# Will this change to a Trainium2 kernel pass its check?

The kernel runs 4 model parts in a row (deberta, vae, musicgen, opt350) on the 8 cores of one Trainium2 chip. It is written with Tile and Bass and kept as a source tree under src/, which a build step joins into one file. The check builds it, runs it in the instruction-level simulator with the race detector on, and compares the outputs with a reference. The source before the change passes.

## The change

~~~diff
--- a/src/deberta/attention.py
+++ b/src/deberta/attention.py
@@ -15,7 +15,7 @@
         self.wide, self.narrow = [env.banks("sa"), env.banks("sa")], env.banks("sb")
         self.early, self.late, self.acc = env.banks("t", BF), env.banks("t", BF), env.banks("o")
         self.c = {n: Counter(env.tc, f"att_{n}") for n in ("wide", "narrow", "half", "min", "exp", "early", "late", "copied", "lcopied", "product", "div", "inv", "store")}
-        self.tiles = [kt, v, *self.s, *self.p, *self.pt, *self.m, *self.low, self.inv, *self.wide, self.narrow, self.early, self.late, self.acc, *others]
+        self.tiles = [kt, v, *self.s, *self.p, *self.pt, *self.m, *self.low, self.inv, *self.wide, self.narrow, self.early, self.late, self.acc, env.consts.wide, *others]
     def scores_wide(self, u):
         c, pe, ps = self.c, self.env.nc.tensor, self.wide[u.i % 2]
         c["half"].wait(pe, u.i - 1)
@@ -87,6 +87,11 @@
         c["inv"].mark(dve.reciprocal(self.inv[:, :n], acc[:, :, E]))
         c["inv"].wait(dve, batch.number + 1)
         c["div"].mark(dve.tensor_tensor(out=self.m[batch.number % 2][:, :n, :], in0=acc[:, :, 0:E], in1=self.inv[:, :n].unsqueeze(2).to_broadcast([128, n, E]), op=ALU.mult))
+    def warm(self, n):
+        c, pe, wide = self.c, self.env.nc.tensor, self.env.consts.wide
+        c["min"].wait(pe, self.units)
+        for _ in range(n):
+            pe.matmul(self.wide[0][:, :512], lhsT=wide[:, :128], rhs=wide[:], start=True, stop=True)
     def store(self, batch):
         c, act = self.c, self.env.nc.scalar
         c["early"].wait(act, c["early"].n)
@@ -121,6 +126,8 @@
                     self.scores_narrow(ahead)
                 if behind:
                     self.copy_late(behind)
+                    if not now:
+                        self.warm(2)
                     self.product(behind)
                 if ended:
                     self.store(ended)
@@ -130,6 +137,8 @@
                 if behind and behind.slot == len(behind.batch.units) - 1:
                     ended = behind.batch
                     self.divide(ended, behind.i)
+                if not (now or behind):
+                    self.warm(4)
             early = [(self.c["store"], batches[main - 1].stored, [batches[0].send])]
             keys.update(done(self.c.values(), self.tiles + [batches[-1].send], early))
 class Batch:
--- a/src/deberta/layer.py
+++ b/src/deberta/layer.py
@@ -14,12 +14,14 @@
         inp, self.x, self.w = self.inputs, {}, {}
         inp.identify("act", "vector")
         self.bv, self.heads = inp.value_bias(), inp.head_vectors()
-        for name, i, n in (("", 2, 1), ("v", 3, 1), ("", 4, 2), ("k", 6, 2), ("q", 8, 2), ("", 0, 2)):
+        for name, i, n in (("", 2, 1), ("v", 3, 1), ("", 4, 2), ("k", 6, 2), ("q", 8, 2)):
             self.x |= inp.x_tiles(i, n)
             if name:
                 self.w[name] = inp.head_columns(name)
         inp.identify("sync")
-        self.tables = {n: inp.table(n) for n in "abr"}
+        self.tables = {"a": inp.table("a")}
+        self.x |= inp.x_tiles(0, 2)
+        self.tables |= {n: inp.table(n) for n in "br"}
     def load_rest(self):
         inp = self.inputs
         self.own_main, self.own_rest = inp.own_rows()
@@ -51,11 +53,12 @@
             else:
                 v.add(i - 1)
         k.add(768, 512)
+        inp.negate(self.tables["a"])
         for i in (0, 1):
             transpose_tile(env, xt, i, self.x[i])
             v.add(9 if i == 0 else 0)
+        self.q.rest()
         k.add(0, 256)
-        inp.negate(self.tables["a"])
         self.q.second()
         v.add(1)
         self.kt, self.v = k.t, v.v
@@ -63,7 +66,6 @@
             inp.negate(self.tables[n])
     def attend(self):
         env = self.env
-        self.q.rest()
         send, send_rest = env.arena("d_send"), env.arena("d_send_rest")
         self.mix_main, self.mix_rest = env.arena("d_mix"), env.arena("d_mix_rest")
         x = Exchange(env, [self.mix_main[:], self.mix_rest[:]], sems=2)
--- a/src/deberta/plan.py
+++ b/src/deberta/plan.py
@@ -10,7 +10,7 @@
     Buf("d_vec1", (128,), BF, "d_in", "d_in"),
     Buf("d_vec1T", (2,), F32, "d_in", "d_in"),
     Buf("d_bv", (128,), BF, "d_in", "d_in"),
-    Buf("d_qtmp", (512,), F32, "d_in", "d_att"),
+    Buf("d_qtmp", (512,), F32, "d_in", "d_in", 2),
     Buf("d_neg", (1,), F32, "d_in", "d_att"),
     Buf("d_pick", (2,), F32, "d_in", "d_att"),
     Buf("d_kT", (T,), BF, "d_in", "d_att"),
--- a/src/deberta/project.py
+++ b/src/deberta/project.py
@@ -25,7 +25,7 @@
     def __init__(self, env, w, bias, xt):
         nc = env.nc
         self.env, self.w, self.xt = env, w, xt
-        self.a, self.b, self.t = env.arena("d_qa"), env.arena("d_qb"), env.arena("d_qtmp")
+        self.a, self.b = env.arena("d_qa"), env.arena("d_qb")
         nc.gpsimd.memset(self.a[E:128, :], 0.0)
         nc.gpsimd.memset(self.b[0:E, :], 0.0)
         self.neg, self.pick = env.arena("d_neg"), env.arena("d_pick")
@@ -35,7 +35,7 @@
         out = self.a[0:E, lo : lo + n].rearrange("p (a b) -> p a b", b=128)
         self.env.nc.scalar.activation(out=out, in_=backwards(ps[0:E, :n]), func=ACT.Identity, bias=self.neg[0:E, :], scale=-SCALE)
     def _even(self, ps):
-        t = self.t[E:128, : ps.shape[1]].rearrange("p (a b) -> p a b", b=128)
+        t = self.env.arena("d_qtmp")[E:128, : ps.shape[1]].rearrange("p (a b) -> p a b", b=128)
         self.env.nc.vector.tensor_scalar(out=t, in0=backwards(ps), scalar1=self.pick[E:128, 0:1], scalar2=self.neg[E:128, :], op0=ALU.mult, op1=ALU.add)
         return t
     def _odd(self, ps, t, at):
~~~

## Review

The diff adds warm, which multiplies into self.wide[0] after a wait on the counter min, and adds env.consts.wide to the tiles. Which counters does each score and product step wait on and mark in src/deberta/attention.py, and who reads self.wide[0]?

~~~text
$ cat -n src/deberta/attention.py | sed -n '1,80p'
1	from src.common.consts import EVEN, ODD
2	from src.common.counters import Counter, done
3	from src.common.env import ACT, ALU, BF
4	from src.deberta.config import E, MAIN0, RT, T
5	SPLIT = 4
6	class Unit:
7	    def __init__(self, head, q, bias):
8	        self.head, self.q, self.bias = head, q, bias
9	class Attention:
10	    def __init__(self, env, kt, v, others):
11	        self.env, self.kt, self.v = env, kt, v
12	        new = lambda n: [env.arena(n), env.arena(n)]
13	        self.s, self.p, self.pt, self.m = new("d_s"), new("d_p"), new("d_pT"), new("d_mixn")
14	        self.low, self.inv = new("d_low"), env.arena("d_inv")
15	        self.wide, self.narrow = [env.banks("sa"), env.banks("sa")], env.banks("sb")
16	        self.early, self.late, self.acc = env.banks("t", BF), env.banks("t", BF), env.banks("o")
17	        self.c = {n: Counter(env.tc, f"att_{n}") for n in ("wide", "narrow", "half", "min", "exp", "early", "late", "copied", "lcopied", "product", "div", "inv", "store")}
18	        self.tiles = [kt, v, *self.s, *self.p, *self.pt, *self.m, *self.low, self.inv, *self.wide, self.narrow, self.early, self.late, self.acc, *others]
19	    def scores_wide(self, u):
20	        c, pe, ps = self.c, self.env.nc.tensor, self.wide[u.i % 2]
21	        c["half"].wait(pe, u.i - 1)
22	        for at in (0, 512):
23	            last = pe.matmul(ps[:, at : at + 512], lhsT=u.q, rhs=self.kt[:, at : at + 512], start=True, stop=True)
24	        c["wide"].mark(last)
25	    def scores_narrow(self, u):
26	        c, pe = self.c, self.env.nc.tensor
27	        c["min"].wait(pe, u.i)
28	        c["narrow"].mark(pe.matmul(self.narrow[:, :256], lhsT=u.q, rhs=self.kt[:, 1024:1280], start=True, stop=True))
29	    def minimum(self, u):
30	        c, dve, s, low = self.c, self.env.nc.vector, self.s[u.i % 2], self.low[u.i % 2]
31	        args = dict(scale=1.0, op0=ALU.add, op1=ALU.min)
32	        c["exp"].wait(dve, u.i - 1)
33	        c["wide"].wait(dve, u.i + 1)
34	        first = dve.tensor_tensor_reduce(out=s[:, :1024], in0=self.wide[u.i % 2][:], in1=u.bias[:, :1024], scalar=3.0e38, accum_out=low[:, 0:1], **args)
35	        c["half"].mark(first)
36	        c["narrow"].wait(dve, u.i + 1)
37	        c["half"].wait(dve, u.i + 1)
38	        last = dve.tensor_tensor_reduce(out=s[:, 1024:], in0=self.narrow[:, :256], in1=u.bias[:, 1024:], scalar=low[:, 0:1], accum_out=low[:, 1:2], **args)
39	        c["min"].mark(last)
40	    def weights(self, u):
41	        c, act = self.c, self.env.nc.scalar
42	        c["late"].wait(act, u.i - 1)
43	        c["min"].wait(act, u.i + 1)
44	        c["exp"].mark(act.activation(out=self.p[u.i % 2][:], in_=self.s[u.i % 2][:], func=ACT.Exp, bias=self.low[u.i % 2][:, 1:2], scale=-1.0))
45	    def turn_early(self, u, ended):
46	        c, pe, ident, n = self.c, self.env.nc.tensor, self.env.consts.ident, u.i if u else self.units
47	        c["copied"].wait(pe, n)
48	        c["store"].wait(pe, c["store"].n)
49	        if u:
50	            c["exp"].wait(pe, u.i + 1)
51	            for r in range(SPLIT):
52	                last = pe.transpose(self.early[:, 128 * r : 128 * (r + 1)], self.p[u.i % 2][:, 128 * r : 128 * (r + 1)], ident[:])
53	        if ended:
54	            c["div"].wait(pe, ended.number + 1)
55	            for i, v in enumerate(ended.units):
56	                at = 128 * (SPLIT + i)
57	                last = pe.transpose(self.early[E * v.head : E * (v.head + 1), at : at + 128], self.m[ended.number % 2][:, i, :], ident[:])
58	        c["early"].mark(last)
59	    def turn_late(self, u):
60	        c, pe = self.c, self.env.nc.tensor
61	        c["lcopied"].wait(pe, u.i)
62	        for r in range(SPLIT, RT):
63	            last = pe.transpose(self.late[:, 128 * (r - SPLIT) : 128 * (r - SPLIT + 1)], self.p[u.i % 2][:, 128 * r : 128 * (r + 1)], self.env.consts.ident[:])
64	        c["late"].mark(last)
65	    def copy_early(self, u):
66	        c, dve = self.c, self.env.nc.vector
67	        c["early"].wait(dve, u.i + 1)
68	        c["product"].wait(dve, u.i - 1)
69	        c["copied"].mark(dve.tensor_copy(out=self.pt[u.i % 2][:, : 128 * SPLIT], in_=self.early[:, : 128 * SPLIT]))
70	    def copy_late(self, u):
71	        c, act = self.c, self.env.nc.scalar
72	        c["late"].wait(act, u.i + 1)
73	        c["product"].wait(act, u.i - 1)
74	        c["lcopied"].mark(act.copy(out=self.pt[u.i % 2][:, 128 * SPLIT :], in_=self.late[:, : 128 * (RT - SPLIT)]))
75	    def product(self, u):
76	        c, pe = self.c, self.env.nc.tensor
77	        c["div"].wait(pe, u.batch.number)
78	        c["copied"].wait(pe, u.i + 1)
79	        c["lcopied"].wait(pe, u.i + 1)
80	        for r in range(RT):
~~~

The lines showed min marked after both reduces at line 39, half at 35 for the reads of self.wide, and scores_wide waiting on half. Next, from the attention.py hunks: how is the unit loop ordered, is self.units the total where warm is called, and how does the tile list self.tiles enter the critical section?

~~~text
$ cat -n src/deberta/attention.py | sed -n '80,150p'
80	        for r in range(RT):
81	            last = pe.matmul(self.acc[:, 65 * u.slot : 65 * u.slot + 65], lhsT=self.pt[u.i % 2][:, 128 * r : 128 * (r + 1)], rhs=self.v[:, r, u.head, :], start=r == 0, stop=r == RT - 1)
82	        c["product"].mark(last)
83	    def divide(self, batch, last_unit):
84	        c, dve, n = self.c, self.env.nc.vector, len(batch.units)
85	        c["product"].wait(dve, last_unit + 1)
86	        acc = self.acc[:, : 65 * n].rearrange("p (u c) -> p u c", c=65)
87	        c["inv"].mark(dve.reciprocal(self.inv[:, :n], acc[:, :, E]))
88	        c["inv"].wait(dve, batch.number + 1)
89	        c["div"].mark(dve.tensor_tensor(out=self.m[batch.number % 2][:, :n, :], in0=acc[:, :, 0:E], in1=self.inv[:, :n].unsqueeze(2).to_broadcast([128, n, E]), op=ALU.mult))
90	    def store(self, batch):
91	        c, act = self.c, self.env.nc.scalar
92	        c["early"].wait(act, c["early"].n)
93	        c["copied"].wait(act, c["copied"].n)
94	        for inst in batch.store(self.early[:, 128 * SPLIT :]):
95	            c["store"].mark(inst)
96	        batch.stored = c["store"].n
97	    def run(self, batches, main):
98	        flat, ended = [], None
99	        for number, b in enumerate(batches):
100	            b.number = number
101	            for slot, u in enumerate(b.units):
102	                u.i, u.slot, u.batch = len(flat), slot, b
103	                flat.append(u)
104	        self.units = len(flat)
105	        get = lambda i: flat[i] if 0 <= i < len(flat) else None
106	        keys = {}
107	        with self.env.tc.tile_critical(name="attention", done=keys):
108	            for i in range(-2, len(flat) + 2):
109	                ahead, following, now, behind = get(i + 2), get(i + 1), get(i), get(i - 1)
110	                if now:
111	                    self.weights(now)
112	                if following:
113	                    self.minimum(following)
114	                if ahead:
115	                    self.scores_wide(ahead)
116	                if now or ended:
117	                    self.turn_early(now, ended)
118	                if now:
119	                    self.copy_early(now)
120	                if ahead:
121	                    self.scores_narrow(ahead)
122	                if behind:
123	                    self.copy_late(behind)
124	                    self.product(behind)
125	                if ended:
126	                    self.store(ended)
127	                    ended = None
128	                if now:
129	                    self.turn_late(now)
130	                if behind and behind.slot == len(behind.batch.units) - 1:
131	                    ended = behind.batch
132	                    self.divide(ended, behind.i)
133	            early = [(self.c["store"], batches[main - 1].stored, [batches[0].send])]
134	            keys.update(done(self.c.values(), self.tiles + [batches[-1].send], early))
135	class Batch:
136	    def __init__(self, units, store, send):
137	        self.units, self.store, self.send = units, store, send
138	def forwards(x):
139	    return x.rearrange("p (a b) -> p a b", b=128)[:, :, ::-1]
140	def batches(env, q, tables, send, send_rest):
141	    ta, tb, tr = (tables[n] for n in "abr")
142	    act, col = env.nc.scalar, env.consts.col
143	    def store_a(first):
144	        return lambda ps: [act.copy(out=send[0:E, first : first + 4, :], in_=forwards(ps[0:E, :]))]
145	    def halves(out, src):
146	        return [act.activation(out=out(4 * h), in_=src, func=ACT.Copy, scale=col(mask, E, 128)) for h, mask in ((0, EVEN), (1, ODD))]
147	    def rest_rows(lo, hi, first, n):
148	        return send_rest[lo:hi, first : first + n, :].rearrange("p s t -> p (s t)").rearrange("p (a b) -> p a b", b=128)
149	    def store_b(ps):
150	        return halves(lambda first: send[E:128, first : first + 4, :], forwards(ps[E:128, :]))
~~~

From the layer.py hunks: in which order are table loads, x tiles, q.rest, k.add, negate and q.second issued, and which of them does the change move?

~~~text
$ cat -n src/deberta/layer.py | sed -n '1,80p'
1	from src.common.env import ACT
2	from src.common.exchange import Collect, Exchange
3	from src.deberta.attention import Attention, batches
4	from src.deberta.config import KD, MAIN0, OWN_MAIN, OWN_REST, T
5	from src.deberta.inputs import Inputs
6	from src.deberta.mlp import Main
7	from src.deberta.project import Keys, Queries, Values, transpose_tile
8	from src.deberta.rest import Rest
9	class Layer:
10	    def __init__(self, env):
11	        self.env = env
12	        self.inputs = Inputs(env)
13	    def load_first(self):
14	        inp, self.x, self.w = self.inputs, {}, {}
15	        inp.identify("act", "vector")
16	        self.bv, self.heads = inp.value_bias(), inp.head_vectors()
17	        for name, i, n in (("", 2, 1), ("v", 3, 1), ("", 4, 2), ("k", 6, 2), ("q", 8, 2), ("", 0, 2)):
18	            self.x |= inp.x_tiles(i, n)
19	            if name:
20	                self.w[name] = inp.head_columns(name)
21	        inp.identify("sync")
22	        self.tables = {n: inp.table(n) for n in "abr"}
23	    def load_rest(self):
24	        inp = self.inputs
25	        self.own_main, self.own_rest = inp.own_rows()
26	        self.mlp_w = {"wo": inp.output_weight()}
27	        self.cols, self.vectors = inp.vectors()
28	        self.mlp_w["up"], self.mlp_w["down"] = inp.mlp_weights()
29	    def project(self):
30	        env, inp = self.env, self.inputs
31	        xt = env.arena("d_xT")
32	        for i in (2, 3):
33	            transpose_tile(env, xt, i, self.x[i])
34	        inp.arrange(self.w["v"])
35	        v = Values(env, self.w["v"], self.bv, xt)
36	        v.add(2)
37	        for i in (4, 5):
38	            transpose_tile(env, xt, i, self.x[i])
39	            v.add(i - 1)
40	        self.heads.turn()
41	        inp.arrange(self.w["k"])
42	        k = Keys(env, self.w["k"], self.heads["k"], xt)
43	        self.q = Queries(env, self.w["q"], self.heads["q"], xt)
44	        k.add(256, 512)
45	        v.add(5)
46	        for i in (6, 7, 8, 9):
47	            transpose_tile(env, xt, i, self.x[i])
48	            if i == 6:
49	                inp.arrange(self.w["q"])
50	                self.q.first()
51	            else:
52	                v.add(i - 1)
53	        k.add(768, 512)
54	        for i in (0, 1):
55	            transpose_tile(env, xt, i, self.x[i])
56	            v.add(9 if i == 0 else 0)
57	        k.add(0, 256)
58	        inp.negate(self.tables["a"])
59	        self.q.second()
60	        v.add(1)
61	        self.kt, self.v = k.t, v.v
62	        for n in "br":
63	            inp.negate(self.tables[n])
64	    def attend(self):
65	        env = self.env
66	        self.q.rest()
67	        send, send_rest = env.arena("d_send"), env.arena("d_send_rest")
68	        self.mix_main, self.mix_rest = env.arena("d_mix"), env.arena("d_mix_rest")
69	        x = Exchange(env, [self.mix_main[:], self.mix_rest[:]], sems=2)
70	        self.load_rest()
71	        att = Attention(env, self.kt, self.v, [self.q.a, self.q.b, *self.tables.values(), env.consts.ident, env.consts.rank])
72	        att.run(batches(env, self.q, self.tables, send, send_rest), 3)
73	        x.scatter(self.mix_main[:], send[:].rearrange("p s t -> p (s t)"), 0)
74	        x.scatter(self.mix_rest[:], send_rest[:].rearrange("p s t -> p (s t)"), 1)
75	        x.close()
76	        self.cols.turn()
77	        self.main = Main(env, self.mlp_w, self.cols, self.vectors)
78	        self.rest = Rest(env, self.mlp_w, self.cols)
79	        env.nc.scalar.preload_act_table(ACT.Gelu_apprx_tanh)
80	    def collect(self, rows):
~~~

From the project.py hunks: which methods allocate and use d_qtmp, and what do rest and second read, write and keep, now that d_qtmp is taken afresh in _even instead of once?

~~~text
$ cat -n src/deberta/project.py | sed -n '1,80p'
1	from src.common.consts import EVEN, ODD
2	from src.common.env import ACT, ALU, BF, F32
3	from src.deberta.config import D, E, KD, MAIN0, RT, SCALE, T
4	def transpose_tile(env, xt, i, x):
5	    nc = env.nc
6	    ps = env.banks("t", BF, D)
7	    for k in range(KD):
8	        nc.tensor.transpose(ps[:, 128 * k : 128 * (k + 1)], x[:, 128 * k : 128 * (k + 1)], env.consts.ident[:])
9	    nc.vector.tensor_copy(out=xt[:, :, 128 * i : 128 * (i + 1)], in_=ps[:].rearrange("p (k t) -> p k t", k=KD))
10	def _project(env, w, xt, lo, n):
11	    ps = env.banks("m")
12	    for k in range(KD):
13	        env.nc.tensor.matmul(ps[:, :n], lhsT=w[:, k, 0:128], rhs=xt[:, k, lo : lo + n], start=k == 0, stop=k == KD - 1)
14	    return ps
15	def backwards(x):
16	    return x.rearrange("p (a b) -> p a b", b=128)[:, :, ::-1]
17	class Keys:
18	    def __init__(self, env, w, bias, xt):
19	        self.env, self.w, self.bias, self.xt = env, w, bias, xt
20	        self.t = env.arena("d_kT")
21	    def add(self, lo, n):
22	        ps = _project(self.env, self.w, self.xt, lo, n)
23	        self.env.nc.scalar.activation(out=self.t[:, lo : lo + n], in_=ps[:, :n], func=ACT.Identity, bias=self.bias, scale=1.0)
24	class Queries:
25	    def __init__(self, env, w, bias, xt):
26	        nc = env.nc
27	        self.env, self.w, self.xt = env, w, xt
28	        self.a, self.b, self.t = env.arena("d_qa"), env.arena("d_qb"), env.arena("d_qtmp")
29	        nc.gpsimd.memset(self.a[E:128, :], 0.0)
30	        nc.gpsimd.memset(self.b[0:E, :], 0.0)
31	        self.neg, self.pick = env.arena("d_neg"), env.arena("d_pick")
32	        nc.vector.tensor_scalar_mul(self.neg[:], bias, -SCALE)
33	        nc.vector.tensor_scalar_mul(self.pick[:], env.consts.rank[:, EVEN : ODD + 1], -SCALE)
34	    def _head_a(self, ps, lo, n):
35	        out = self.a[0:E, lo : lo + n].rearrange("p (a b) -> p a b", b=128)
36	        self.env.nc.scalar.activation(out=out, in_=backwards(ps[0:E, :n]), func=ACT.Identity, bias=self.neg[0:E, :], scale=-SCALE)
37	    def _even(self, ps):
38	        t = self.t[E:128, : ps.shape[1]].rearrange("p (a b) -> p a b", b=128)
39	        self.env.nc.vector.tensor_scalar(out=t, in0=backwards(ps), scalar1=self.pick[E:128, 0:1], scalar2=self.neg[E:128, :], op0=ALU.mult, op1=ALU.add)
40	        return t
41	    def _odd(self, ps, t, at):
42	        out = self.b[E:128, at : at + ps.shape[1]].rearrange("p (a b) -> p a b", b=128)
43	        self.env.nc.vector.scalar_tensor_tensor(out=out, in0=backwards(ps), scalar=self.pick[E:128, 1:2], in1=t, op0=ALU.mult, op1=ALU.add)
44	    def first(self):
45	        ps = _project(self.env, self.w, self.xt, MAIN0, 512)
46	        self._head_a(ps, MAIN0, 512)
47	        self.kept = self._even(ps[E:128, :])
48	    def second(self):
49	        ps = _project(self.env, self.w, self.xt, MAIN0 + 512, 512)
50	        self._head_a(ps, MAIN0 + 512, 512)
51	        self._odd(ps[E:128, :], self.kept, 0)
52	    def rest(self):
53	        ps = _project(self.env, self.w, self.xt, 0, 256)
54	        self._head_a(ps, 0, 256)
55	        self._odd(ps[E:128, 128:256], self._even(ps[E:128, 0:128]), 512)
56	class Values:
57	    def __init__(self, env, w, bias, xt):
58	        self.env, self.w, self.bias, self.xt = env, w, bias, xt
59	        self.v = env.arena("d_v")
60	        env.nc.vector.memset(self.v[:, :, :, E : E + 1], 1.0)
61	    def add(self, i):
62	        ps = self.env.banks("m")
63	        for k in range(KD):
64	            self.env.nc.tensor.matmul(ps[:, :128], lhsT=self.xt[:, k, 128 * i : 128 * (i + 1)], rhs=self.w[:, k, 0:128], start=k == 0, stop=k == KD - 1)
65	        pair = lambda x: x.rearrange("p (h e) -> p h e", h=2)
66	        self.env.nc.vector.tensor_add(out=self.v[:, i, :, 0:E], in0=pair(ps[:, :128]), in1=pair(self.bias[:]))
~~~

From the plan.py hunk: which buffers share the d_in to d_att span, and which buffers start after d_in and could be placed over d_qtmp?

~~~text
$ cat -n src/deberta/plan.py | sed -n '1,80p'
1	from src.common.arena import Buf
2	from src.common.env import BF, F32
3	from src.deberta.config import D, KD, KF, OWN_MAIN, OWN_REST, RT, T
4	from src.deberta.inputs import WA, WB, WR
5	BUFFERS = [
6	    Buf("d_x", (2, D), BF, "d_in", "d_in", 6),
7	    Buf("d_xT", (KD, T), BF, "d_in", "d_att"),
8	    *(Buf(f"d_w{n}", (KD, 192), BF, "d_in", "d_in") for n in "kv"),
9	    Buf("d_wq", (KD, 192), BF, "d_in", "d_att"),
10	    Buf("d_vec1", (128,), BF, "d_in", "d_in"),
11	    Buf("d_vec1T", (2,), F32, "d_in", "d_in"),
12	    Buf("d_bv", (128,), BF, "d_in", "d_in"),
13	    Buf("d_qtmp", (512,), F32, "d_in", "d_att"),
14	    Buf("d_neg", (1,), F32, "d_in", "d_att"),
15	    Buf("d_pick", (2,), F32, "d_in", "d_att"),
16	    Buf("d_kT", (T,), BF, "d_in", "d_att"),
17	    Buf("d_qa", (T,), BF, "d_in", "d_att"),
18	    Buf("d_qb", (640,), BF, "d_in", "d_att"),
19	    Buf("d_v", (RT, 2, 65), BF, "d_in", "d_att"),
20	    *(Buf(f"d_bias_{n}", (w,), BF, "d_in", "d_att") for n, w in (("a", WA), ("b", WB), ("r", WR))),
21	    Buf("d_s", (T,), F32, "d_att", "d_att", 2),
22	    Buf("d_p", (T,), BF, "d_att", "d_att", 2),
23	    Buf("d_pT", (T,), BF, "d_att", "d_att", 2),
24	    Buf("d_low", (2,), F32, "d_att", "d_att", 2),
25	    Buf("d_inv", (4,), F32, "d_att", "d_att"),
26	    Buf("d_mixn", (4, 64), BF, "d_att", "d_att", 2),
27	    Buf("d_send", (8, OWN_MAIN), BF, "d_att", "d_att"),
28	    Buf("d_send_rest", (8, OWN_REST), BF, "d_att", "d_att"),
29	    Buf("d_mix", (8, OWN_MAIN), BF, "d_att", "d_mlp"),
30	    Buf("d_mix_rest", (8, OWN_REST), BF, "d_att", "d_mlp"),
31	    Buf("d_own", (D,), BF, "d_in", "d_mlp"),
32	    Buf("d_own_rest", (D,), BF, "d_in", "d_mlp"),
33	    Buf("d_wo", (8, D), BF, "d_in", "d_mlp"),
34	    Buf("d_up", (KD, KF * 128), BF, "d_in", "v2"),
35	    Buf("d_down", (KF, D), BF, "d_in", "v3"),
36	    Buf("d_vec2", (128,), BF, "d_in", "d_att"),
37	    Buf("d_vec2T", (60,), F32, "d_att", "v3"),
38	    Buf("d_rows", (2, D), BF, "d_in", "d_mlp"),
39	    Buf("dm_t", (D,), BF, "d_mlp", "v1"),
40	    Buf("dm_x1T", (KD, OWN_MAIN), BF, "d_mlp", "d_mlp"),
41	    Buf("dm_hid", (KF, OWN_MAIN), BF, "d_mlp", "d_mlp"),
42	    Buf("dm_y", (D,), BF, "v1", "v3"),
43	    *(Buf(f"dr_{n}", (KD, OWN_REST), t, "d_mlp", "v3") for n, t in (("z", F32), ("c", F32), ("w", BF), ("x1T", BF), ("yT", BF))),
44	    Buf("dr_hid", (KF, OWN_REST), BF, "v1", "v3"),
45	    Buf("dr_y", (D,), BF, "v2", "m1"),
46	]
~~~

The loop runs i from -2, so now and behind are both None at i = -2 and i = -1, and the added warm(4) is also reached there, with PE waiting for min to reach self.units (line 104). Where do Counter, done, arena and consts.wide live?

~~~text
$ grep -rnE 'class Counter|def done|def arena|def banks|class Buf|\.wide\b|class Arena|tile_critical|def advance|WINDOW' src
src/deberta/attention.py:15:        self.wide, self.narrow = [env.banks("sa"), env.banks("sa")], env.banks("sb")
src/deberta/attention.py:18:        self.tiles = [kt, v, *self.s, *self.p, *self.pt, *self.m, *self.low, self.inv, *self.wide, self.narrow, self.early, self.late, self.acc, *others]
src/deberta/attention.py:20:        c, pe, ps = self.c, self.env.nc.tensor, self.wide[u.i % 2]
src/deberta/attention.py:34:        first = dve.tensor_tensor_reduce(out=s[:, :1024], in0=self.wide[u.i % 2][:], in1=u.bias[:, :1024], scalar=3.0e38, accum_out=low[:, 0:1], **args)
src/deberta/attention.py:107:        with self.env.tc.tile_critical(name="attention", done=keys):
src/common/arena.py:4:class Buf:
src/common/arena.py:34:class Arena:
src/common/stream.py:13:        with env.tc.tile_critical(name=f"load{self.count}", done={(sem, 16 * len(copies)): list(tiles)}):
src/common/counters.py:1:class Counter:
src/common/counters.py:12:def done(counters, tiles, early=()):
src/common/consts.py:27:        self.wide = new("c_wide")
src/common/consts.py:28:        nc.vector.memset(self.wide[:], 0.0)
src/common/consts.py:47:            env.nc.tensor.matmul(ps[:, :512], lhsT=self.wide[:, :128], rhs=self.wide[:], start=True, stop=True)
src/common/pipeline.py:10:    with env.tc.tile_critical(name=name, done=keys):
~~~

Line 2 of attention.py imports Counter from src.common.counters. What do wait, mark and done do there, in particular for a count larger than the number already marked?

~~~text
$ cat -n src/common/counters.py | sed -n '1,60p'
1	class Counter:
2	    def __init__(self, tc, name):
3	        self.sem, self.n, self.seen = tc.alloc_semaphore(name), 0, {}
4	    def mark(self, inst):
5	        inst.then_inc(self.sem, 1)
6	        self.n += 1
7	        return self.n
8	    def wait(self, engine, n):
9	        if n > self.seen.get(id(engine), 0):
10	            self.seen[id(engine)] = n
11	            engine.wait_ge(self.sem, n)
12	def done(counters, tiles, early=()):
13	    out = {(c.sem, c.n): list(tiles) for c in counters}
14	    for c, n, some in early:
15	        out[(c.sem, n)] = out.get((c.sem, n), []) + list(some)
16	    return out
~~~

Counter.wait (lines 8 to 11) issues wait_ge for n unclamped, so warm(4) at i = -2 blocks PE. From the grep hit src/common/arena.py: how are the two d_qtmp slots of span d_in placed, and may the build fail on memory earlier?

~~~text
$ cat -n src/common/arena.py | sed -n '1,80p'
1	from concourse import mybir
2	from src.common.env import F32
3	ALIGN = 32
4	class Buf:
5	    def __init__(self, name, cols, dtype, first, last, bufs=1):
6	        self.name, self.cols, self.dtype, self.bufs = name, tuple(cols), dtype, bufs
7	        self.first, self.last = first, last
8	        n = mybir.dt.size(dtype)
9	        for c in self.cols:
10	            n *= c
11	        self.slot = -(-n // ALIGN) * ALIGN
12	        self.size = self.slot * bufs
13	def place(bufs, stages, limit):
14	    at = {s: i for i, s in enumerate(stages)}
15	    span = {b.name: (at[b.first], at[b.last]) for b in bufs}
16	    assert len(span) == len(bufs), "two buffers share a name"
17	    order = sorted(bufs, key=lambda b: (-(b.size * (1 + span[b.name][1] - span[b.name][0])), -b.size, b.name))
18	    placed, offsets = [], {}
19	    for b in order:
20	        lo, hi = span[b.name]
21	        busy = sorted((o, o + n) for o, n, l, h in placed if l <= hi and lo <= h)
22	        offset = 0
23	        for a, z in busy:
24	            if a - offset >= b.size:
25	                break
26	            offset = max(offset, z)
27	        assert offset + b.size <= limit, f"no room for {b.name}: {b.size} bytes from {offset}, limit {limit}"
28	        placed.append((offset, b.size, lo, hi))
29	        offsets[b.name] = offset
30	    return offsets
31	def peaks(bufs, stages):
32	    at = {s: i for i, s in enumerate(stages)}
33	    return {s: sum(b.size for b in bufs if at[b.first] <= i <= at[b.last]) for i, s in enumerate(stages)}
34	class Arena:
35	    def __init__(self, env, pool, bufs, stages, limit):
36	        self.pool, self.env = pool, env
37	        self.bufs = {b.name: b for b in bufs}
38	        self.offsets = place(bufs, stages, limit)
39	        self.top = max(self.offsets[b.name] + b.size for b in bufs)
40	    def __call__(self, name):
41	        b = self.bufs[name]
42	        return self.pool.tile([128, *b.cols], b.dtype, name=name, offset=self.offsets[name], bufs=b.bufs)
43	class Banks:
44	    BANK = 2048
45	    def __init__(self, pool, roles):
46	        self.pool, self.roles = pool, roles
47	    def __call__(self, role, dtype=F32, cols=None):
48	        first, width, slots = self.roles[role]
49	        cols = cols or width * self.BANK // mybir.dt.size(dtype)
50	        return self.pool.tile([128, cols], dtype, name=f"ps_{role}", tag=f"ps_{role}", offset=first * self.BANK, bufs=slots)
~~~

The unit count self.units was not shown by the lines so far. From the function batches in src/deberta/attention.py: how many units do the batches hold, so that the wait of warm(4) at i = -2 is above what can be reached?

~~~text
$ cat -n src/deberta/attention.py | sed -n '135,185p'
135	class Batch:
136	    def __init__(self, units, store, send):
137	        self.units, self.store, self.send = units, store, send
138	def forwards(x):
139	    return x.rearrange("p (a b) -> p a b", b=128)[:, :, ::-1]
140	def batches(env, q, tables, send, send_rest):
141	    ta, tb, tr = (tables[n] for n in "abr")
142	    act, col = env.nc.scalar, env.consts.col
143	    def store_a(first):
144	        return lambda ps: [act.copy(out=send[0:E, first : first + 4, :], in_=forwards(ps[0:E, :]))]
145	    def halves(out, src):
146	        return [act.activation(out=out(4 * h), in_=src, func=ACT.Copy, scale=col(mask, E, 128)) for h, mask in ((0, EVEN), (1, ODD))]
147	    def rest_rows(lo, hi, first, n):
148	        return send_rest[lo:hi, first : first + n, :].rearrange("p s t -> p (s t)").rearrange("p (a b) -> p a b", b=128)
149	    def store_b(ps):
150	        return halves(lambda first: send[E:128, first : first + 4, :], forwards(ps[E:128, :]))
151	    def store_rest(ps):
152	        a = act.copy(out=rest_rows(0, E, 0, 8), in_=forwards(ps[0:E, 0:256]))
153	        return [a, *halves(lambda first: rest_rows(E, 128, first, 4), forwards(ps[E:128, 256:384]))]
154	    a = [Unit(0, q.a[:, MAIN0 + 128 * k : MAIN0 + 128 * (k + 1)], ta[:, 896 - 128 * k : 896 - 128 * k + T]) for k in range(8)]
155	    b = [Unit(1, q.b[:, 128 * k : 128 * (k + 1)], tb[:, 384 - 128 * k : 384 - 128 * k + T]) for k in range(4)]
156	    rest = [Unit(0, q.a[:, 128 * k : 128 * (k + 1)], ta[:, 1152 - 128 * k : 1152 - 128 * k + T]) for k in range(2)]
157	    rest.append(Unit(1, q.b[:, 512:640], tr[:, 0:T]))
158	    return [Batch(a[0:4], store_a(0), send), Batch(b, store_b, send), Batch(a[4:8], store_a(4), send), Batch(rest, store_rest, send_rest)]
~~~

The grep placed consts.wide at lines 27 and 28 of src/common/consts.py, with a matmul on it at line 47. What shape and lifetime has c_wide?

~~~text
$ cat -n src/common/consts.py | sed -n '1,60p'
1	import numpy as np
2	import concourse.bass as bass
3	from concourse.masks import make_identity
4	from src.common.arena import Buf
5	from src.common.env import ALU, BF, F32
6	EVEN, ODD, LEFT_OK, RIGHT_OK, FIRST = 0, 1, 2, 3, 4
7	SEL_LEFT, SEL_RIGHT, SEL_OWN = 8, 16, 24
8	WIDTH = 32
9	def rank_table():
10	    t = np.zeros((8, WIDTH), np.float32)
11	    for r in range(8):
12	        t[r, EVEN], t[r, ODD] = float(r % 2 == 0), float(r % 2)
13	        t[r, LEFT_OK], t[r, RIGHT_OK] = float(r > 0), float(r < 7)
14	        t[r, FIRST] = float(r == 0)
15	        if r > 0:
16	            t[r, SEL_LEFT + r - 1] = 1.0
17	        if r < 7:
18	            t[r, SEL_RIGHT + r + 1] = 1.0
19	        t[r, SEL_OWN + r] = 1.0
20	    return t
21	def make_flip(nc, t):
22	    nc.gpsimd.memset(t[:], 0.0)
23	    nc.gpsimd.affine_select(out=t[:], in_=t[:], pattern=[[1, 128]], compare_op=ALU.not_equal, fill=1.0, base=-127, channel_multiplier=1)
24	class Consts:
25	    def __init__(self, env):
26	        nc, new = env.nc, env.arena
27	        self.wide = new("c_wide")
28	        nc.vector.memset(self.wide[:], 0.0)
29	        self.ident, self.identf, self.flip = new("c_ident"), new("c_identf"), new("c_flip")
30	        make_identity(nc, self.ident[:])
31	        make_identity(nc, self.identf[:])
32	        make_flip(nc, self.flip)
33	        self.one, self.ones = new("c_one"), new("c_ones")
34	        self.onesf = new("c_onesf")
35	        nc.gpsimd.memset(self.onesf[:], 1.0)
36	        self.minus_half, self.rank = new("c_half"), new("c_rank")
37	        self.row = new("c_row")
38	        nc.vector.memset(self.row[:], 1.0)
39	        nc.vector.memset(self.one[:], 1.0)
40	        nc.vector.memset(self.ones[:], 1.0)
41	        nc.vector.memset(self.minus_half[:], -0.5)
42	        table = nc.inline_tensor(rank_table(), name="rank_table")
43	        nc.gpsimd.dma_start(out=self.rank[:], in_=table[bass.ds(nc.gpsimd.partition_id(), 1), :].to_broadcast([128, WIDTH]))
44	    def warm(self, env, n):
45	        ps = env.banks("w")
46	        for _ in range(n):
47	            env.nc.tensor.matmul(ps[:, :512], lhsT=self.wide[:, :128], rhs=self.wide[:], start=True, stop=True)
48	    def col(self, i, lo=0, hi=128):
49	        return self.rank[lo:hi, i : i + 1]
50	def buffers(first, last):
51	    sizes = (("ident", 128, BF), ("identf", 128, F32), ("flip", 128, BF), ("one", 1, F32), ("row", 128, BF), ("wide", 512, BF), ("ones", 128, BF), ("onesf", 128, F32), ("half", 1, F32), ("rank", WIDTH, F32))
52	    return [Buf(f"c_{name}", (n,), dtype, first, last) for name, n, dtype in sizes]
~~~

The function place in src/common/arena.py (lines 13 to 30) asserts a limit, batches holds four lists of 4, 4, 4 and 3 units, and consts.wide is 512 columns BF with a span passed in. Which limit, stages, span and widths apply, to decide whether the second d_qtmp slot fits?

~~~text
$ grep -rnE 'Arena\(|buffers\(|STAGES|limit|LIMIT|^(D|E|H|F|KD|KF|T|RT|MAIN0|OWN_MAIN|OWN_REST|WA|WB|WR|WA, .*|[A-Z0-9_, ]+) = ' src
src/opt350/config.py:1:B, D, E, S, FF = 24, 1024, 64, 128, 4096
src/opt350/config.py:2:KD = D // 128
src/opt350/config.py:3:OWN_FF = 512
src/opt350/config.py:4:KF = OWN_FF // 128
src/opt350/config.py:5:EPS = 1e-05
src/opt350/config.py:6:SCALE = 0.125
src/opt350/plan.py:4:BH = 2 * B
src/opt350/plan.py:5:BUFFERS = [
src/opt350/attention.py:3:BH = 2 * B
src/stages.py:1:STAGES = ("d_in", "d_att", "d_mlp", "v1", "v2", "v3", "m1", "m2", "m3", "o1", "o2")
src/main.py:3:PAIRS = ("core_a", "core_b")
src/main.py:4:ALL = ("core_a", "core_b", "hbm")
src/deberta/config.py:1:T, D, E, FF = 1280, 768, 64, 3072
src/deberta/config.py:2:KD, KF, RT = D // 128, FF // 128, T // 128
src/deberta/config.py:3:EPS = 1e-05
src/deberta/config.py:4:SCALE = 0.125
src/deberta/config.py:5:MAIN0, MAIN, REST = 256, 1024, 256
src/deberta/config.py:6:OWN_MAIN, OWN_REST = 128, 32
src/deberta/config.py:7:BIAS_W = 2559
src/deberta/inputs.py:5:WA, WB, WR = 2432, 1664, 1280
src/deberta/mlp.py:6:HALVES = (slice(0, 384), slice(384, 768))
src/deberta/mlp.py:7:PER = 4
src/deberta/plan.py:5:BUFFERS = [
src/deberta/rest.py:5:N = OWN_REST
src/deberta/attention.py:5:SPLIT = 4
src/musicgen/config.py:1:T, D, DM, E, FF = 128, 1024, 768, 64, 4096
src/musicgen/config.py:2:KD, KM = D // 128, DM // 128
src/musicgen/config.py:3:OWN_D, OWN_FF = 128, 512
src/musicgen/config.py:4:KF = OWN_FF // 128
src/musicgen/config.py:5:EPS = 1e-05
src/musicgen/config.py:6:SCALE = 0.125
src/musicgen/config.py:7:MASKED = 1.0e30
src/musicgen/layer.py:11:NEXT = 24
src/musicgen/layer.py:12:HALVES = (slice(0, 512), slice(512, 1024))
src/musicgen/plan.py:4:BUFFERS = [
src/vae/config.py:1:T, C, GROUPS = 1024, 512, 32
src/vae/config.py:2:KC = C // 128
src/vae/config.py:3:OWN = 128
src/vae/config.py:4:EPS = 1e-06
src/vae/config.py:5:SCALE = 0.044194174
(74 lines in all)
~~~

Which other Buf entries in src have a span that covers stage d_in, and so compete with the larger d_qtmp for room?

~~~text
$ grep -rnE 'Buf\(.*(d_in|first|last)|"d_in"|roles|"sa"' src
src/opt350/plan.py:26:    Buf("o_last", (128,), F32, "o1", "o1"),
src/stages.py:1:STAGES = ("d_in", "d_att", "d_mlp", "v1", "v2", "v3", "m1", "m2", "m3", "o1", "o2")
src/deberta/plan.py:6:    Buf("d_x", (2, D), BF, "d_in", "d_in", 6),
src/deberta/plan.py:7:    Buf("d_xT", (KD, T), BF, "d_in", "d_att"),
src/deberta/plan.py:8:    *(Buf(f"d_w{n}", (KD, 192), BF, "d_in", "d_in") for n in "kv"),
src/deberta/plan.py:9:    Buf("d_wq", (KD, 192), BF, "d_in", "d_att"),
src/deberta/plan.py:10:    Buf("d_vec1", (128,), BF, "d_in", "d_in"),
src/deberta/plan.py:11:    Buf("d_vec1T", (2,), F32, "d_in", "d_in"),
src/deberta/plan.py:12:    Buf("d_bv", (128,), BF, "d_in", "d_in"),
src/deberta/plan.py:13:    Buf("d_qtmp", (512,), F32, "d_in", "d_att"),
src/deberta/plan.py:14:    Buf("d_neg", (1,), F32, "d_in", "d_att"),
src/deberta/plan.py:15:    Buf("d_pick", (2,), F32, "d_in", "d_att"),
src/deberta/plan.py:16:    Buf("d_kT", (T,), BF, "d_in", "d_att"),
src/deberta/plan.py:17:    Buf("d_qa", (T,), BF, "d_in", "d_att"),
src/deberta/plan.py:18:    Buf("d_qb", (640,), BF, "d_in", "d_att"),
src/deberta/plan.py:19:    Buf("d_v", (RT, 2, 65), BF, "d_in", "d_att"),
src/deberta/plan.py:20:    *(Buf(f"d_bias_{n}", (w,), BF, "d_in", "d_att") for n, w in (("a", WA), ("b", WB), ("r", WR))),
src/deberta/plan.py:25:    Buf("d_inv", (4,), F32, "d_att", "d_att"),
src/deberta/plan.py:31:    Buf("d_own", (D,), BF, "d_in", "d_mlp"),
src/deberta/plan.py:32:    Buf("d_own_rest", (D,), BF, "d_in", "d_mlp"),
src/deberta/plan.py:33:    Buf("d_wo", (8, D), BF, "d_in", "d_mlp"),
src/deberta/plan.py:34:    Buf("d_up", (KD, KF * 128), BF, "d_in", "v2"),
src/deberta/plan.py:35:    Buf("d_down", (KF, D), BF, "d_in", "v3"),
src/deberta/plan.py:36:    Buf("d_vec2", (128,), BF, "d_in", "d_att"),
src/deberta/plan.py:38:    Buf("d_rows", (2, D), BF, "d_in", "d_mlp"),
src/deberta/attention.py:15:        self.wide, self.narrow = [env.banks("sa"), env.banks("sa")], env.banks("sb")
src/vae/plan.py:12:    Buf("v_first", (KC,), F32, "d_mlp", "v3"),
src/schedule.py:23:    "sa": (4, 2, 2),
src/common/arena.py:45:    def __init__(self, pool, roles):
src/common/arena.py:46:        self.pool, self.roles = pool, roles
src/common/arena.py:48:        first, width, slots = self.roles[role]
src/common/consts.py:52:    return [Buf(f"c_{name}", (n,), dtype, first, last) for name, n, dtype in sizes]
~~~

The printed lines did not show the arena limit; the 74-line list was cut. They did show that no other plan names d_in and that d_qtmp grows by one 2048-byte slot (512 F32). Does the check stop at the PE wait that warm(4) places at i = -2?

## Verdict

1. The change moves table loads, negate(a) and q.rest(), gives d_qtmp two slots in d_in, and adds warm to the attention loop.
2. d_qtmp: first() keeps its slot in self.kept (project.py:47) until second() reads it (line 51). rest() now runs between them and takes a slot of its own through bufs=2 (arena.py:42). Its input, columns 0 to 256 of xT, follows both transposes in layer.py:54-56. Closed on these lines, except for how Tile retires slots, which was not read.
3. Memory: one more 2048-byte slot in d_in. The limit was not read; open, but likely fits.
4. self.wide[0]: warm waits for min to reach self.units, after every read of self.wide at attention.py:34. The last warm(4) has no mark of its own; this release was not worked through and stays open.
5. PE order, the heaviest risk: the loop starts at i = -2 (line 108), and get returns None for negative indices (line 105). At i = -2 and i = -1 both now and behind are None, so "not (now or behind)" calls warm(4) there too, not just after the end. Counter.wait emits wait_ge unclamped (counters.py:8-11). With 4+4+4+3 = 15 units (lines 154-158), PE waits for min >= 15 after scores_wide and scores_narrow of unit 0 alone. DVE can mark min once; minimum of unit 1 needs wide >= 2 (line 33), from a matmul queued on PE behind that wait. Neither can proceed: deadlock.

Forecast: deadlock.

## The check

~~~text
tile_stack_deberta_vae_musicgen_opt350.py: 39 modules, 1950 lines
E   concourse.bass_interp.DeadlockException: Deadlock detected!
Core 0 deadlocked waiting for Sem139 (att_store), sem=0 is_ge 4 in I-20788
Core 0 deadlocked waiting for Sem130 (att_min), sem=1 is_ge 15 in I-538
Core 0 deadlocked waiting for Sem127 (att_wide), sem=1 is_ge 2 in I-556
Core 0 deadlocked waiting for Sem130 (att_min), sem=1 is_ge 2 in I-20784
Core 0 deadlocked waiting for Sem125 (collective_0_88), sem=0 is_ge 16 in I-1229
(cores stuck: [0, 1, 2, 3, 4, 5, 6, 7]; every core's waits and its program are in check.log)
1 failed
~~~

## Finding the cause

The run stopped with att_min at 1 and a wait for 15 on it, and att_wide at 1 with a wait for 2. The grep named src/schedule.py line 23 for bank role sa. Which roles share those banks, and which span does c_wide get?

~~~text
$ cat -n src/schedule.py | sed -n '1,70p'
1	from concourse.bass import MemoryType
2	from src.common.arena import Arena, Banks
3	from src.common.consts import Consts, buffers
4	from src.common.stream import Stream
5	from src.common.weave import Filler
6	from src.deberta import layer as deberta
7	from src.deberta.config import MAIN0, T
8	from src.deberta.plan import BUFFERS as DEBERTA
9	from src.musicgen import layer as musicgen
10	from src.musicgen.plan import BUFFERS as MUSICGEN
11	from src.opt350 import layer as opt350
12	from src.opt350.plan import BUFFERS as OPT350
13	from src.stages import STAGES
14	from src.vae import layer as vae
15	from src.vae.config import HALO, KC, OWN
16	from src.vae.plan import BUFFERS as VAE
17	SMALL_SLOTS = 4
18	ARENA_BYTES = 188 * 1024
19	ROLES = {
20	    "t": (0, 1, 2),
21	    "o": (2, 1, 1),
22	    "sb": (3, 1, 1),
23	    "sa": (4, 2, 2),
24	    "a": (2, 1, 2),
25	    "g": (2, 1, 1),
26	    "r": (3, 1, 1),
27	    "m": (4, 1, 4),
28	    "w": (4, 1, 4),
29	}
30	def run_all(env):
31	    tc = env.tc
32	    with (
33	        tc.tile_pool(name="small", bufs=SMALL_SLOTS) as small,
34	        tc.tile_pool(name="arena", bufs=1) as arena,
35	        tc.tile_pool(name="banks", bufs=1, space=MemoryType.PSUM) as banks,
36	        tc.manual_schedule(),
37	    ):
38	        env.small_pool = small
39	        env.arena = Arena(env, arena, [*buffers(STAGES[0], STAGES[-1]), *DEBERTA, *VAE, *MUSICGEN, *OPT350], STAGES, ARENA_BYTES)
40	        env.banks = Banks(banks, ROLES)
41	        stages(env)
42	def stages(env):
43	    d, v, m, o = deberta.Layer(env), vae.Layer(env), musicgen.Layer(env), opt350.Layer(env)
44	    env.stream = Stream(env)
45	    d.load_first()
46	    env.consts = Consts(env)
47	    env.consts.warm(env, 8)
48	    hold = env.stream.hold
49	    d.project()
50	    d.attend()
51	    hold(d.mix_main[:])
52	    v.w.convs()
53	    v.w.projections()
54	    m.weights.outputs()
55	    d.main.attention_output(d.mix_main, d.own_main)
56	    v.prepare()
57	    d.main.up()
58	    rest = Filler(env.tc)
59	    rest.add(d.rest.attention_output(d.mix_rest, d.own_rest))
60	    d.main.down(rest.step)
61	    rest.drain()
62	    v.w.turn()
63	    v.share_first(d.main.t, d.cols["g_m"], d.cols["b_m"])
64	    rest.add(d.rest.mlp())
65	    d.main.result(v.xh[:, :, HALO : HALO + OWN], KC)
66	    rest.step(2)
67	    hold(v.got[:8])
68	    m.weights.source()
69	    v.first(rest.step)
70	    rest.step(2)
~~~

The messages name instructions I-538, I-556 and I-20784 for the waits on att_min and att_wide. Which engines hold these waits in check.log, and what stands next to them?

~~~text
$ grep -rnE 'I-538\b|I-556\b|I-20784\b|I-20788\b' check.log
19: Core 0 deadlocked waiting for Sem139 (att_store), sem=0 is_ge 4 in instruction I-20788
20: Core 0 deadlocked waiting for Sem130 (att_min), sem=1 is_ge 15 in instruction I-538
21: Core 0 deadlocked waiting for Sem127 (att_wide), sem=1 is_ge 2 in instruction I-556
22: Core 0 deadlocked waiting for Sem130 (att_min), sem=1 is_ge 2 in instruction I-20784
70: I-539:  PE Matmult no_sync_deps=[I-538] out=[dt.float32@ps_sa_526_set:[[1024, 128], [1, 512]]] in=[dt.bfloat16@c_wide_185_set:[[512, 128], [1, 512]], dt.bfloat16@c_wide_185_set:[[512, 128], [1, 128]]] start_tensor_calc=True stop_tensor_calc=True tile_size=(128, 128) tile_position=(0, 0)  layer=timed_kernel
82: I-557: DVE TENSOR_TENSOR_REDUCE_ADD_MIN no_sync_deps=[I-556] wait:S[load_1]>=64 out=[dt.float32@d_s_516_set:[[1280, 128], [1, 1024]], dt.float32@d_low_524_set:[[2, 128], [1, 1]]] in=[dt.float32@ps_sa_527_set:[[1024, 128], [1, 1024]], dt.bfloat16@d_bias_a_165_set+768:[[2432, 128], [1, 1024]], 30000000000000000000000
105: I-579: ACT Activation no_sync_deps=[I-20784] wait:S[DVE_88]>=36 out=[dt.bfloat16@d_p_518_set:[[1280, 128], [1, 1280]]] in=[dt.float32@d_s_516_set:[[1280, 128], [1, 1280]], dt.float32@d_low_524_set+1:[[2, 128], [1, 1]], -1, 0] func=ActivationFunctionType.Exp  update:S[att_exp]++1 layer=timed_kernel
2189: Core 6 deadlocked waiting for Sem139 (att_store), sem=0 is_ge 4 in instruction I-20788
2190: Core 6 deadlocked waiting for Sem130 (att_min), sem=1 is_ge 15 in instruction I-538
2191: Core 6 deadlocked waiting for Sem127 (att_wide), sem=1 is_ge 2 in instruction I-556
2192: Core 6 deadlocked waiting for Sem130 (att_min), sem=1 is_ge 2 in instruction I-20784
2240: I-539:  PE Matmult no_sync_deps=[I-538] out=[dt.float32@ps_sa_526_set:[[1024, 128], [1, 512]]] in=[dt.bfloat16@c_wide_185_set:[[512, 128], [1, 512]], dt.bfloat16@c_wide_185_set:[[512, 128], [1, 128]]] start_tensor_calc=True stop_tensor_calc=True tile_size=(128, 128) tile_position=(0, 0)  layer=timed_kernel
2252: I-557: DVE TENSOR_TENSOR_REDUCE_ADD_MIN no_sync_deps=[I-556] wait:S[load_1]>=64 out=[dt.float32@d_s_516_set:[[1280, 128], [1, 1024]], dt.float32@d_low_524_set:[[2, 128], [1, 1]]] in=[dt.float32@ps_sa_527_set:[[1024, 128], [1, 1024]], dt.bfloat16@d_bias_a_165_set+768:[[2432, 128], [1, 1024]], 300000000000000000000
2275: I-579: ACT Activation no_sync_deps=[I-20784] wait:S[DVE_88]>=36 out=[dt.bfloat16@d_p_518_set:[[1280, 128], [1, 1280]]] in=[dt.float32@d_s_516_set:[[1280, 128], [1, 1280]], dt.float32@d_low_524_set+1:[[2, 128], [1, 1]], -1, 0] func=ActivationFunctionType.Exp  update:S[att_exp]++1 layer=timed_kernel
2482: Core 1 deadlocked waiting for Sem139 (att_store), sem=0 is_ge 4 in instruction I-20788
2483: Core 1 deadlocked waiting for Sem130 (att_min), sem=1 is_ge 15 in instruction I-538
2484: Core 1 deadlocked waiting for Sem127 (att_wide), sem=1 is_ge 2 in instruction I-556
2485: Core 1 deadlocked waiting for Sem130 (att_min), sem=1 is_ge 2 in instruction I-20784
[cut]
~~~

warm(4) leaves no mark on its last matmul, so the release of self.wide[0] through done at attention.py line 143 is not tied to it. Which other callers of banks in src use roles, and so may follow on these banks?

~~~text
$ grep -rnE 'banks\(' src
src/opt350/layer.py:32:        nc, ps = self.env.nc, self.env.banks("a")
src/opt350/layer.py:39:        first, ps = ps is None, self.env.banks("a") if ps is None else ps
src/opt350/layer.py:77:        ps = env.banks("t", BF, D)
src/opt350/attention.py:8:        ps = env.banks("t", BF, 8 * S)
src/opt350/attention.py:29:    ps = env.banks("m")
src/opt350/attention.py:36:    s = env.banks("a")
src/opt350/attention.py:48:    tp = env.banks("a")
src/opt350/attention.py:52:    o = env.banks("m")
src/opt350/attention.py:57:    pl = env.banks("a")
src/deberta/mlp.py:16:            ps = self.env.banks("a")
src/deberta/mlp.py:53:        pipeline(env, "up", groups, [env.banks("m") for _ in range(4)], [w, x, self.hid, self.cols.t])
src/deberta/mlp.py:62:        ps = env.banks("t", BF, D)
src/deberta/project.py:6:    ps = env.banks("t", BF, D)
src/deberta/project.py:11:    ps = env.banks("m")
src/deberta/project.py:62:        ps = self.env.banks("m")
src/deberta/rest.py:27:        w, ident, ps = self.w["wo"], self.env.consts.ident, self.env.banks("m")
src/deberta/rest.py:40:            ps = env.banks("m")
src/deberta/rest.py:47:        ps = env.banks("r")
src/deberta/rest.py:56:        ps = env.banks("t", BF, D)
src/deberta/attention.py:15:        self.wide, self.narrow = [env.banks("sa"), env.banks("sa")], env.banks("sb")
src/deberta/attention.py:16:        self.early, self.late, self.acc = env.banks("t", BF), env.banks("t", BF), env.banks("o")
src/musicgen/layer.py:60:        banks = [env.banks("a") for _ in HALVES]
src/musicgen/layer.py:98:        self.hid, sums = self.buf("hid"), env.banks("g")
src/musicgen/layer.py:112:        pipeline(env, "m_up", groups, [env.banks("m"), env.banks("m")], [self.w["up"], ht, self.hid])
src/vae/layer.py:37:        ps = env.banks("t", BF, 4 * KC)
src/vae/layer.py:101:        ps = env.banks("t", BF, C)
src/vae/layer.py:107:        ps = env.banks("t", BF, C)
src/vae/groups.py:25:        ps = env.banks("g")
src/vae/groups.py:38:        ps = env.banks("g")
src/vae/conv.py:3:    banks = [env.banks("m") for _ in range(KC)]
src/vae/attention.py:27:        ps = env.banks("t", BF, C)
src/vae/attention.py:39:        ps = env.banks("m")
src/vae/attention.py:51:    nc, ident, pt, o = env.nc, env.consts.ident, env.arena("v_pT"), env.banks("g")
src/vae/attention.py:53:        ps = env.banks("t", BF, 512)
src/vae/attention.py:66:        ps = env.banks("t", BF, 256)
src/vae/weights.py:25:            ps = env.banks("t", BF, C)
src/common/products.py:4:    ps = env.banks("t", BF, n * rows)
src/common/products.py:10:    ps = ps if ps is not None else env.banks("m")[:, :n]
src/common/products.py:15:    ps = ps if ps is not None else env.banks("m")[:n, : cols.stop - cols.start]
src/common/products.py:20:    ps = env.banks("m")[:, :cols]
(49 lines in all)
~~~

schedule.py gives c_wide all stages (line 39) and roles sa, m and w the banks from 4 on, with 188 KiB of arena; check.log shows I-539, a PE matmul on c_wide, with the wait I-538 in its no_sync_deps. In src/deberta/inputs.py, what do identify, x_tiles, table and negate do for the reordered loads?

~~~text
$ cat -n src/deberta/inputs.py | sed -n '1,80p'
1	import concourse.bass as bass
2	from src.common.env import ACT
3	from src.common.stream import Columns
4	from src.deberta.config import BIAS_W, D, E, KD, KF, MAIN0, OWN_MAIN, OWN_REST
5	WA, WB, WR = 2432, 1664, 1280
6	class Ids:
7	    def __init__(self, engine):
8	        self.pid = engine.partition_id()
9	        self.g, self.half = self.pid // 2, self.pid % 2
10	        self.head_a, self.head_b = self.g * 3 + self.half * 2, self.g * 3 + 1
11	class Inputs:
12	    def __init__(self, env):
13	        self.env, self.nc, self.queue = env, env.nc, env.nc.scalar
14	    def x_tiles(self, i, n=1):
15	        t = self.env.arena("d_x")
16	        src = self.env.ins["deberta_x"][128 * i : 128 * (i + n), :].rearrange("(a p) d -> p a d", p=128)
17	        self.env.stream.load([t], [(t[:, :n, :], src)])
18	        return {i + j: t[:, j, :] for j in range(n)}
19	    def identify(self, *engines):
20	        for name in engines:
21	            setattr(self, name, Ids({"sync": self.nc.sync, "act": self.queue, "vector": self.nc.vector}[name]))
22	    def head_columns(self, name):
23	        src = self.env.ins[f"deberta_w_{name}"].rearrange("(k p) n -> p k n", p=128)
24	        t = self.env.arena(f"d_w{name}")
25	        self.env.stream.load([t], [(t[:], src)])
26	        return t
27	    def arrange(self, t):
28	        self.nc.vector.tensor_copy(out=t[:, :, 0:E], in_=t[:, :, bass.ds(self.vector.half * 128, E)])
29	    def head_vectors(self):
30	        c = Columns(self.env, "d_vec1", 2)
31	        for n in "kq":
32	            b = self.env.ins[f"deberta_b_{n}"]
33	            c.add_halves(n, b[bass.ds(self.act.half * 128, E)], b[E : 2 * E])
34	        c.load(self.queue)
35	        return c
36	    def value_bias(self):
37	        b = self.env.ins["deberta_b_v"]
38	        t = self.env.arena("d_bv")
39	        halves = (b[bass.ds(self.act.half * 128, E)], b[E : 2 * E])
40	        self.env.stream.load([t], [(t[:, E * i : E * (i + 1)], h.unsqueeze(0).to_broadcast([128, E])) for i, h in enumerate(halves)], self.queue)
41	        return t
42	    def table(self, name):
43	        bias, ids = self.env.ins["deberta_pos_bias"].flatten(), self.sync
44	        head, shift, width = {
45	            "a": (ids.head_a, 0, WA), "b": (ids.head_b, 512 - ids.half * 512, WB), "r": (ids.head_b, 1152 - ids.half * 128, WR),
46	        }[name]
47	        at = bias[bass.ds(head * BIAS_W + shift, 1)]
48	        t = self.env.arena(f"d_bias_{name}")
49	        self.env.stream.load([t], [(t[:], bass.AP(at.tensor, at.offset, [[1, 128], [1, width]]))])
50	        return t
51	    def negate(self, t):
52	        self.nc.scalar.activation(out=t[:], in_=t[:], func=ACT.Copy, scale=-1.0)
53	    def own_rows(self):
54	        x = self.env.ins["deberta_x"]
55	        main, rest = self.env.arena("d_own"), self.env.arena("d_own_rest")
56	        self.env.stream.load([main, rest], [
57	            (main[:], x[bass.ds(self.sync.pid * OWN_MAIN + MAIN0, OWN_MAIN), :]),
58	            (rest[:OWN_REST, :], x[bass.ds(self.sync.pid * OWN_REST, OWN_REST), :]),
59	        ])
60	        return main, rest
61	    def output_weight(self):
62	        t = self.env.arena("d_wo")
63	        heads = self.env.ins["deberta_w_o"].rearrange("(g h e) n -> e g h n", g=4, h=3)
64	        at = t[:].rearrange("p (g q) n -> p g q n", q=2)
65	        copies = []
66	        for q in range(2):
67	            copies += [(at[0:E, :, q, :], heads[:, :, 2 * q, :]), (at[E:128, :, q, :], heads[:, :, 1, :])]
68	        self.env.stream.load([t], copies)
69	        return t
70	    def vectors(self):
71	        env, ins = self.env, self.env.ins
72	        c, rows = Columns(env, "d_vec2", 60), env.arena("d_rows")
73	        for n in ("b_up", "g_a", "b_a", "g_m", "b_m", "b_o", "b_down"):
74	            c.add(n, ins[f"deberta_{n}"])
75	        c.load()
76	        env.stream.load([rows], [(rows[0:1, i, :], ins[f"deberta_{n}"].unsqueeze(0)) for i, n in enumerate(("b_o", "b_down"))])
77	        return c, rows
78	    def mlp_weights(self):
79	        up, down = self.env.arena("d_up"), self.env.arena("d_down")
80	        src = self.env.ins["deberta_w_up"].rearrange("(k p) n -> p k n", p=128)
~~~

inputs.py showed that identify makes per-engine ids, x_tiles and table each start a stream load into a tile, and negate is an ACT activation; nothing there relates to the waits that hung. Does the kernel pass once warm(4) is limited to the iteration after the last unit?

The message names att_min at 1 with a wait for 15 in I-538 (in check.log it is in the no_sync_deps of I-539, a PE matmul of warm that writes ps_sa), and att_wide at 1 with a wait for 2 on DVE in I-556. In run, i starts at -2, and get(i) and get(i - 1) are None for i = -2 and i = -1 as well as at the end. The added test "if not (now or behind)" therefore calls warm(4) at i = -2, when PE has issued the scores of unit 0 alone. PE then waits for all 15 minima (4 + 4 + 4 + 3 units). The scores of unit 1, which minimum of unit 1 needs on DVE through att_wide >= 2, stand behind that wait on PE, so neither engine can go on.

~~~diff
--- a/src/deberta/attention.py
+++ b/src/deberta/attention.py
@@ -137,7 +137,7 @@
                 if behind and behind.slot == len(behind.batch.units) - 1:
                     ended = behind.batch
                     self.divide(ended, behind.i)
-                if not (now or behind):
+                if i > len(flat):
                     self.warm(4)
             early = [(self.c["store"], batches[main - 1].stored, [batches[0].send])]
             keys.update(done(self.c.values(), self.tiles + [batches[-1].send], early))
~~~

The check likely passes: warm(4) then runs once, at i = len(flat) + 1, after every minimum has been issued ahead of it, and the other added warm(2) stays at i = len(flat). One point left open is the unmarked last matmul of warm(4), which may still conflict with a later user of the sa banks.

~~~text
tile_stack_deberta_vae_musicgen_opt350.py: 39 modules, 1950 lines
Relative error of output 0 in the simulator: 3.900e-03
Relative error of output 1 in the simulator: 4.738e-03
Relative error of output 2 in the simulator: 5.710e-03
Relative error of output 3 in the simulator: 1.147e-02
1 passed
~~~

## Why

In src/deberta/attention.py, the loop of run starts at i = -2, where get returns None for both now and behind, so the added test "not (now or behind)" called warm(4) there as well as after the last unit. Of the scores, PE had then issued those of unit 0 alone, and warm made it wait for att_min >= 15. On DVE, the minimum of unit 1 waits for att_wide >= 2; the scores of unit 1, which bring that mark, stood behind PE's wait. The run stopped with both counters at 1; with just that test changed to i > len(flat), the check passed. In these runs, PE's waits on att_min held where the scores that those minima need came earlier on PE; the wait for 15 put before the scores of unit 1 hung.

Read before the verdict: src/deberta/attention.py:1-80, src/deberta/attention.py:80-150, src/deberta/layer.py:1-80, src/deberta/project.py:1-80, src/deberta/plan.py:1-80, src/common/counters.py:1-60, src/common/arena.py:1-80, src/deberta/attention.py:135-185, src/common/consts.py:1-60.
